# Will this change to a Trainium2 kernel pass its check?

The kernel runs 3 model parts in a row (gemma, jetmoe, whisper) on the 8 cores of one Trainium2 chip. It is written with Tile and Bass and kept as a source tree under src/, which a build step joins into one file. The check builds it, runs it in the instruction-level simulator with the race detector on, and compares the outputs with a reference. The source before the change passes.

## The change

~~~diff
--- a/src/common/plan.py
+++ b/src/common/plan.py
@@ -81,6 +81,7 @@
 BANKS = {
     "gemma": {
         "xT": (0, 1, 6),
+        "xT_late": (2, 3, 6),
         "k": 2,
         "v": 3,
         "q": (4, 5),
@@ -89,8 +90,8 @@
         "pT": 1,
         "mix": 7,
         "g_a2": 0,
-        "g_m2": 4,
-        "y": (2, 3),
+        "g_m2": 7,
+        "y": (4, 5, 7, 7),
         "row_y": 1,
         "row_x": 7,
         "row_z": 0,
--- a/src/gemma/attention.py
+++ b/src/gemma/attention.py
@@ -40,6 +40,6 @@
     for h in range(2):
         pairs = [(k.v[j // 2][:, h, j % 2, :], pT[:, P * i : P * i + P]) for i, j in enumerate(keys)]
         accumulate(nc, mix[:, h, :], pairs)
-    k.last_mix = copy(nc, ACT, k.mix[t][:], mix[:])
+    copy(nc, ACT, k.mix[t][:], mix[:])
     k.ex.everyone(k.mixT[t][:], k.mix[t][:], **slots(2)).wait()
 
--- a/src/gemma/loads.py
+++ b/src/gemma/loads.py
@@ -24,11 +24,13 @@
     tables = [(k.rot_raw[:, i], by_tile(ins[name])) for i, name in enumerate(("cos", "sin"))]
     wk, wv, wq = by_row(k.wk, "w_k", 6), by_row(k.wv, "w_v", 6), by_row(k.wq, "w_q", 3)
     wo = in_steps(k.wo, by_tile(ins["w_o"]), 2)
-    loads = [x(0), x(1), wk, Load([k.rot_raw], tables), wv, x(2), x(3), wq, wo]
-    loads += [main_rows(k, "w_gate", 0, 2), rest(k, "w_gate")]
-    k.stream.section("gemma_first", loads, window=[(8, 8)])
+    loads, window = [x(0), x(1), wk, Load([k.rot_raw], tables), wv], [(8, 8)]
+    for more, in_flight in (([wq, x(2), x(3), wo], 5), ([main_rows(k, "w_gate", 0, 2)], 3), ([rest(k, "w_gate")], 8)):
+        window.append((sum(len(load.pieces) for load in loads), in_flight))
+        loads += more
+    k.stream.section("gemma_first", loads, window=window)
 def load_first_up(k, after):
-    k.stream.section("gemma_up0", [main_rows(k, "w_up", 0, 2), rest(k, "w_up")], after=after, window=[(0, 3), (N_CORES, 8)])
+    k.stream.section("gemma_up0", [main_rows(k, "w_up", 0, 2), rest(k, "w_up")], after=after, window=[(0, 4), (N_CORES, 8)])
 def main_rows(k, name, g, step):
     w = k.w_all[name, g]
     dst = w[:].rearrange("p (R j) c -> p R j c", j=2)
--- a/src/gemma/mlp.py
+++ b/src/gemma/mlp.py
@@ -17,8 +17,7 @@
     for m in range(6):
         name, j = NAMES[m // 3], m % 3
         accumulate(nc, ps[name][:, j, :], hidden_pairs(k, name, g, t, j))
-        if m % 3:
-            yield
+        yield
     r2, h = spread_scale(k, t), k.hid_mine[n % len(k.hid_mine)]
     scratch = k.gate[:], k.gelu[i][:], k.up[i][:]
     gated(nc, AF.Gelu_apprx_tanh, h[:], ps["w_gate"][:], ps["w_up"][:], r2, scratch)
--- a/src/gemma/oproj.py
+++ b/src/gemma/oproj.py
@@ -27,7 +27,9 @@
     k.column = by_core(k, DVE, k.nc.vector, dict(column=lambda rank: COLS * rank))["column"]
 def residual(k, t):
     r = scale(k, t, "y")
+    yield
     scaled_sum(k.nc, k.x1[:, t, :], k.yg[t][:], r, k.x[t][:, bass.ds(k.column, COLS)])
+    yield
     square_sum(k.nc, k.x1[:, t, :], k.mine[t][:, 1:2], k.junk[:], ROOT_D)
 def mlp_input(k, t):
     nc, x1 = k.nc, k.x1[:, t, :]
--- a/src/gemma/order_attention.py
+++ b/src/gemma/order_attention.py
@@ -2,7 +2,7 @@
 from src.common.types import ACT, DVE, P
 from src.gemma.attention import attend, make_mask
 from src.gemma.config import KD, NT
-from src.gemma.loads import load_attention, load_first_up, load_gains, load_gate_up
+from src.gemma.loads import load_attention, load_first_up, load_gains
 from src.gemma.oproj import column_register, mlp_input, output_projection, residual, share
 from src.gemma.plan import open_early, place_attention, place_loads, place_mlp
 from src.gemma.qkv import (
@@ -39,84 +39,77 @@
     rot0, k.rot1 = rotary_tables(k, 0), rotary_tables(k, 1)
     run(rot0, 1)
     run(project_v(k, 0))
-    transpose_x(k, 2, (0, 1), DVE)
-    transpose_x(k, 2, (2,), ACT)
     run(rot0)
-    transpose_x(k, 3, (0, 1), DVE)
-    transpose_x(k, 3, (2,), ACT)
-    input_stats(k, 2)
-    input_stats(k, 3)
-    run(project_k(k, 1))
-    run(rotate_k(k, 0))
-    input_scale(k, 1)
-    run(project_v(k, 1))
-    run(k.rot1, 1)
 def gains(k):
     k.g_a2 = make_row_gain(k, "work", "g_a2", 0)
     k.g_m2 = make_row_gain(k, "keep", "g_m2", 1)
     k.gm = make_gain(k, "work", "gm", k.gm_raw[:], [P, 2])
     k.gr = make_gain(k, "work", "gr", k.gr_raw[:], [16, 2])
-def attention(k):
-    q0, q1, q2, q3 = (project_q(k, t) for t in range(NT))
+def first_tiles(k):
+    q0, q1, k.q2, k.q3 = (project_q(k, t) for t in range(NT))
     a0, a1, k.a2, k.a3 = (attend(k, t) for t in range(NT))
-    k1 = rotate_k(k, 1)
+    run(q0, 5)
+    run(rotate_k(k, 0))
     run(q0)
-    run(q1, 1)
-    run(k.rot1)
-    run(q1, 1)
+    run(q1, 2)
     run(a0, 1)
     run(q1, 2)
-    run(a0, 1)
-    run(q2, 1)
-    run(a0, 1)
+    run(a0, 2)
     run(q1)
-    run(q2, 1)
     run(a0)
-    run(q2, 1)
+    transpose_x(k, 2, (0,), DVE)
     run(a1, 1)
+    transpose_x(k, 2, (1,), DVE)
+    run(a1, 1)
+    transpose_x(k, 2, (2,), ACT)
+    run(a1, 1)
+    transpose_x(k, 3, (0,), DVE)
+    run(a1)
+    transpose_x(k, 3, (1,), DVE)
+    input_stats(k, 2)
+    transpose_x(k, 3, (2,), DVE)
+def output(k):
+    o0, o1, k.o2, k.o3 = (output_projection(k, t) for t in range(NT))
+    r0, r1, *others = (residual(k, t) for t in range(NT))
+    k1, v1 = project_k(k, 1), project_v(k, 1)
+    run(o0, 3)
     run(k1, 1)
-    run(q2, 1)
-    run(a1, 1)
+    share(k, 0, "y")
     run(k1)
-    run(q2, 1)
-    run(q3, 3)
-    run(a1, 1)
-    run(q2)
-    run(q3, 1)
-    run(a1)
-    run(q3)
+    input_stats(k, 3)
+    gains(k)
+    run(o0)
+    run(o1, 2)
+    input_scale(k, 1)
+    run(k.rot1, 1)
+    run(o1, 1)
+    run(v1, 1)
+    run(k.q2, 1)
+    share(k, 1, "y")
+    run(r0, 1)
+    run(k.rot1)
+    run(v1)
+    run(r0, 1)
+    run(k.q2, 2)
+    mlp_input(k, 0)
+    load_first_up(k, k.last_x1T)
+    run(r0)
+    run(k.q2, 2)
+    run(rotate_k(k, 1))
+    run(k.q2)
+    run(o1)
+    run(k.q3, 2)
+    run(r1, 2)
+    run(k.a2, 1)
+    run(k.q3, 3)
+    mlp_input(k, 1)
+    run(k.a2, 1)
+    run(k.q3)
     run(k.a2, 1)
     run(k.a3, 1)
-    run(k.a2, 1)
-    run(k.a3, 1)
-def output(k):
-    o0, o1, k.o2, k.o3 = (output_projection(k, t) for t in range(NT))
-    run(o0, 3)
     run(k.a2)
-    share(k, 0, "y")
-    run(k.a3, 1)
-    run(k.a3)
-    load_first_up(k, k.last_mix)
-    gains(k)
-    run(o0)
-    run(o1, 3)
-    k.warm(3, 5)
-    share(k, 1, "y")
-    residual(k, 0)
-    run(k.o2, 1)
-    mlp_input(k, 0)
-    run(o1)
-    run(k.o2, 2)
-    k.warm(3, 5)
-    share(k, 2, "y")
-    residual(k, 1)
-    run(k.o3, 1)
-    mlp_input(k, 1)
-    load_gate_up(k, 1, k.last_x1T, step=2, window=[(0, 4)])
-    run(k.o2)
-    share(k, 0, "x")
-    run(k.o3, 2)
+    k.residuals = (r1, *others)
 def attention_half(k):
-    for part in (begin, project, attention, output):
+    for part in (begin, project, first_tiles, output):
         part(k)
 
--- a/src/gemma/order_mlp.py
+++ b/src/gemma/order_mlp.py
@@ -3,49 +3,69 @@
 from src.gemma.down import down, output_columns
 from src.gemma.loads import load_down, load_gate_up
 from src.gemma.mlp import gate_up, gate_up_pipeline, send_hidden
-from src.gemma.oproj import mlp_input, mlp_scale, residual, share
+from src.gemma.oproj import mlp_input, mlp_scale, share
 from src.gemma.plan import place_hidden
 def first_units(k):
     k.hid = {}
     s0, s1, s2, s3 = (mlp_scale(k, t) for t in range(NT))
     u0, u1, u2, u3 = (gate_up(k, 0, t, t) for t in range(NT))
+    r1, r2, r3 = k.residuals
+    run(u0, 1)
+    run(k.a3, 1)
+    run(u0, 1)
+    run(k.a3, 1)
+    run(u0, 1)
+    run(k.a3)
+    load_gate_up(k, 1, k.last_x1T, step=2, window=[(0, 4)])
+    run(r1)
+    share(k, 0, "x")
+    run(u1, 1)
+    share(k, 1, "x")
+    run(u1, 1)
+    run(s0, 1)
+    run(u1, 1)
+    run(s0)
+    run(k.o2, 3)
+    run(s1, 1)
+    run(u0, 1)
+    share(k, 2, "y")
+    run(k.o2)
+    run(s1)
+    run(k.o3, 3)
     run(u0, 1)
     share(k, 3, "y")
     run(k.o3)
-    share(k, 1, "x")
     run(u0, 1)
-    residual(k, 2)
+    run(r2, 2)
     run(u1, 1)
     mlp_input(k, 2)
-    run(s0, 1)
+    run(r2)
+    run(u0)
     run(u1, 1)
-    run(s0)
-    residual(k, 3)
-    run(u0, 1)
+    run(r3, 2)
+    run(u1, 1)
+    mlp_input(k, 3)
+    run(r3)
+    run(u1)
     share(k, 2, "x")
-    mlp_input(k, 3)
-    run(s1, 1)
-    run(u0, 1)
-    run(s1)
-    run(u0)
+    run(u2, 1)
     share(k, 3, "x")
-    run(u1, 2)
+    run(u2, 1)
     place_hidden(k, range(NT))
     k.ex.settle()
     k.ex_hid = k.net.open(k.hid.values(), sends=12, lanes=5)
     load_gate_up(k, 2)
     load_down(k, "wo", 8)
-    send_hidden(k, 0, 0, 0)
+    run(s2, 1)
     run(u2, 1)
-    run(s2, 1)
-    run(u1)
-    send_hidden(k, 0, 1, 1)
-    run(u2, 1)
+    run(u3, 1)
     run(s2)
-    run(u2, 2)
     run(s3, 1)
+    for t in range(2):
+        send_hidden(k, 0, t, t)
     run(u3, 1)
     run(s3)
+    run(u3, 1)
     run(u2)
     send_hidden(k, 0, 2, 2)
     run(u3)
--- a/src/gemma/qkv.py
+++ b/src/gemma/qkv.py
@@ -24,7 +24,7 @@
     src = k.x[t][:].rearrange("p (m k) -> p k m", k=KD)
     xT, cols = k.xT[t // 2], slice(P * (t % 2), P * (t % 2) + P)
     for g in groups:
-        ps = k.map.bank("xT", [P, 6, P], BF16, turn=g)
+        ps = k.map.bank("xT" if t < 2 else "xT_late", [P, 6, P], BF16, turn=g)
         turn(k.nc, k.const.ident, [(ps[:, j, :], src[:, 6 * g + j, :]) for j in range(6)])
         six = slice(6 * g, 6 * g + 6)
         evacuate_scaled(k.nc, engine, xT[:, six, cols], ps[:], k.ga[:, six])
~~~

## Review

The change moves PSUM banks, load order, residual yields and the schedule of the gemma half. Which banks does src/common/plan.py give each gemma name, and which turns do the tuples in BANKS give?

~~~text
$ cat -n src/common/plan.py | sed -n '80,159p'
80	PLAN = {"all": _ALL, "gemma": _GEMMA, "jetmoe": _JETMOE, "whisper": _WHISPER}
81	BANKS = {
82	    "gemma": {
83	        "xT": (0, 1, 6),
84	        "k": 2,
85	        "v": 3,
86	        "q": (4, 5),
87	        "rot": 7,
88	        "scores": (6, 0),
89	        "pT": 1,
90	        "mix": 7,
91	        "g_a2": 0,
92	        "g_m2": 4,
93	        "y": (2, 3),
94	        "row_y": 1,
95	        "row_x": 7,
96	        "row_z": 0,
97	        "sum_y": 0,
98	        "sum_x": 6,
99	        "sum_z": 0,
100	        "x1T": 0,
101	        "r2": 6,
102	        "w_gate": (4, 2),
103	        "w_up": (5, 3),
104	        "w_gate_section": (0, 2, 4),
105	        "w_up_section": (1, 3, 5),
106	        "y2": (6, 7),
107	    },
108	    "jetmoe": {
109	        "route": 5,
110	        "weigh": 4,
111	        "all": tuple(range(N_BANKS)),
112	        "x_turned": (6, 0),
113	        "shared": (0, 0, 6, 0),
114	        "shared_turned": (6, 7),
115	        "shared_rows": (6, 7),
116	        "gathered": (1, 2, 3, 4, 5, 7),
117	        "dense": (1, 2, 3, 6),
118	        "cut": ({"vector": 0, "scalar": 1}, {"vector": 2, "scalar": 3}, {"vector": 4}, {"scalar": 5}),
119	        "turned": ((6, 7), (6, 7), (6, 7), (6, 7)),
120	        "sums": ({"vector": 0, "scalar": 1}, {"vector": 2, "scalar": 3}, {"vector": 2}, {"scalar": 3}),
121	    },
122	    "whisper": {
123	        "hT": (7, 5),
124	        "x_own": 4,
125	        "qk": 6,
126	        "v": 7,
127	        "qkT": 5,
128	        "qkcT": 7,
129	        "self_scores": (6, 5, 7),
130	        "self_pT": 6,
131	        "self_mix": 5,
132	        "memT": (0, 1),
133	        "kv": (2, 3, 4),
134	        "kv_last": (6, 7),
135	        "columns": (5, 6),
136	        "gram": 7,
137	        "cq_rows": 0,
138	        "cq_gb": 5,
139	        "cq": 7,
140	        "cqT": 7,
141	        "cqcT": 5,
142	        "cross_scores": (0, 3),
143	        "cross_pT": (0, 1, 3, 4),
144	        "norm": 0,
145	        "cross_mix": (2, 5),
146	        "up_rows": (0, 1),
147	        "upgb": 4,
148	        "x2T": 7,
149	        "up": (0, 1, 2, 3, 4),
150	        "spread3": 6,
151	        "down": (7, 5, 0),
152	        "reduce": 4,
153	    },
154	}
~~~

Lines 82 to 107 list the gemma banks. Hazards now in view: y at banks 4, 5, 7, 7 against w_gate, w_up, q and rot; xT_late at 2, 3 against k and v. In src/gemma/qkv.py, how do project_k, project_v, project_q, rotate_k and transpose_x yield, which bank and engine does each use, and which tiles does each read?

~~~text
$ cat -n src/gemma/qkv.py | sed -n '1,77p'
1	from src.common.matmul import accumulate, accumulate_in_steps, copy, evacuate_scaled, turn
2	from src.common.norms import rsqrt, square_sum
3	from src.common.order import run
4	from src.common.spread import spread_row
5	from src.common.types import ACT, AF, ALU, BF16, DVE, F32, P
6	from src.gemma.config import COLS, EPS, KD, ROOT_D
7	def load_tables(k):
8	    k.nc.scalar.activation(out=k.junk[:, 0:1], in_=k.const.ones32[:, 0:1], func=AF.Exp)
9	def make_gain(k, region, name, raw, shape):
10	    gain = k.map.tile(region, name, shape, F32)
11	    k.nc.vector.tensor_scalar_add(gain[:], raw, 1.0)
12	    return gain
13	def make_row_gain(k, region, name, i):
14	    ps = k.map.bank(name, [P, COLS])
15	    spread_row(k, ps[:], k.g2_raw[:, i, :])
16	    return make_gain(k, region, name, ps[:], [P, COLS])
17	def input_stats(k, t):
18	    square_sum(k.nc, k.x[t][:], k.sx[:, t : t + 1], k.junk_x[:], ROOT_D)
19	def input_scale(k, u):
20	    two = slice(2 * u, 2 * u + 2)
21	    k.nc.gpsimd.tensor_scalar_add(k.sx_eps[:, two], k.sx[:, two], EPS)
22	    rsqrt(k, k.ra[:, two], k.sx_eps[:, two])
23	def transpose_x(k, t, groups, engine):
24	    src = k.x[t][:].rearrange("p (m k) -> p k m", k=KD)
25	    xT, cols = k.xT[t // 2], slice(P * (t % 2), P * (t % 2) + P)
26	    for g in groups:
27	        ps = k.map.bank("xT", [P, 6, P], BF16, turn=g)
28	        turn(k.nc, k.const.ident, [(ps[:, j, :], src[:, 6 * g + j, :]) for j in range(6)])
29	        six = slice(6 * g, 6 * g + 6)
30	        evacuate_scaled(k.nc, engine, xT[:, six, cols], ps[:], k.ga[:, six])
31	def project_k(k, u):
32	    ps = k.map.bank("k", [P, 256])
33	    yield from accumulate_in_steps(k.nc, ps[:], [(k.wk[:, kk, :], k.xT[u][:, kk, :]) for kk in range(KD)], (8,))
34	    copy(k.nc, DVE, k.k_mine[u][:], ps[:])
35	    k.ex.both(lambda parity: (k.k_raw[u][:, parity, :], k.k_mine[u][:])).wait()
36	def project_v(k, u):
37	    ps = k.map.bank("v", [P, 2, P])
38	    for i in range(2):
39	        tokens = slice(P * i, P * i + P)
40	        accumulate(k.nc, ps[:, i, :], [(k.xT[u][:, kk, tokens], k.wv[:, kk, :]) for kk in range(KD)])
41	        if i == 0:
42	            yield
43	    evacuate_scaled(k.nc, ACT, k.v_mine[u][:], ps[:], k.ra[:, 2 * u : 2 * u + 2])
44	    k.ex.both(lambda parity: (k.v[u][:, parity, :, :], k.v_mine[u][:])).wait()
45	def project_q(k, t):
46	    ps = k.map.bank("q", [P, 2, P], turn=t)
47	    tokens = slice(P * (t % 2), P * (t % 2) + P)
48	    for h in range(2):
49	        pairs = [(k.wq[:, kk, P * h : P * h + P], k.xT[t // 2][:, kk, tokens]) for kk in range(KD)]
50	        yield from accumulate_in_steps(k.nc, ps[:, h, :], pairs, (8, 17))
51	    raw = k.q_raw[t % 2]
52	    copy(k.nc, ACT, raw[:], ps[:])
53	    yield
54	    run(rotate(k, k.qT[t][:], raw[:], slice(P * t, P * t + P), k.tmp_q))
55	def rotary_tables(k, u):
56	    nc = k.nc
57	    for i in range(2):
58	        for t in (2 * u, 2 * u + 1):
59	            nc.vector.tensor_scalar_mul(k.rot[:, i, t, :], k.rot_raw[:, i, t, :], k.ra[:, t : t + 1])
60	    yield
61	    ps = k.map.bank("rot", [P, 2, 256], BF16)
62	    moves = [(ps[:, i, P * t : P * t + P], k.rot[:, i, 2 * u + t, :]) for i in range(2) for t in range(2)]
63	    turn(nc, k.const.ident, moves)
64	    cols = slice(256 * u, 256 * u + 256)
65	    copy(nc, DVE, k.cs[:, 0, cols], ps[:, 0, :])
66	    copy(nc, DVE, k.cs[:, 2, cols], ps[:, 1, :])
67	    nc.vector.tensor_scalar_mul(k.cs[:, 1, cols], ps[:, 1, :], -1.0)
68	def rotate(k, out, raw, cols, tmp):
69	    nc, shape = k.nc, list(raw.shape)
70	    a, b = tmp[0][:], tmp[1][:]
71	    nc.vector.tensor_tensor(out=a, in0=raw, in1=k.cs[:, 0:1, cols].to_broadcast(shape), op=ALU.mult)
72	    for h in range(2):
73	        nc.vector.tensor_tensor(out=b[:, h, :], in0=raw[:, 1 - h, :], in1=k.cs[:, 1 + h, cols], op=ALU.mult)
74	    yield
75	    nc.vector.tensor_tensor(out=out, in0=a, in1=b, op=ALU.add)
76	def rotate_k(k, u):
77	    return rotate(k, k.kT[u][:], k.k_raw[u][:], slice(256 * u, 256 * u + 256), k.tmp_k)
~~~

Next is src/gemma/attention.py. How many times does attend yield, and which k and v tiles does it read for each t?

~~~text
$ cat -n src/gemma/attention.py | sed -n '1,44p'
1	from src.common.constants import select
2	from src.common.exchange import slots
3	from src.common.matmul import accumulate, copy, turn_out
4	from src.common.norms import divide_rows, exponentials
5	from src.common.types import ACT, AF, ALU, DVE, P
6	from src.gemma.config import BIG, CAP, NEG, SCORE
7	def make_mask(k):
8	    k.mask = k.map.tile("work", "mask", [P, 3, P])
9	    k.nc.gpsimd.memset(k.mask[:], 0.0)
10	    select(k.nc, k.mask[:, 0, :], ALU.is_ge, NEG, -1, -1, 1)
11	    select(k.nc, k.mask[:, 2, :], ALU.is_ge, NEG, 0, 1, -1)
12	def attend(k, t):
13	    nc = k.nc
14	    first = max(t - 2, 0)
15	    keys = list(range(first, t + 1))
16	    n = P * len(keys)
17	    s = k.map.bank("scores", [P, n], turn=t)
18	    for u in sorted({j // 2 for j in keys}):
19	        mine = [j for j in keys if j // 2 == u]
20	        lo, count = mine[0], len(mine)
21	        at = slice(P * (lo % 2), P * (lo % 2) + P * count)
22	        out = s[:, P * (lo - first) : P * (lo - first + count)]
23	        accumulate(nc, out, [(k.qT[t][:, h, :], k.kT[u][:, h, at]) for h in range(2)])
24	    i = t % 2
25	    th, p, pT, st = (k.att[i][f"{name}{i}"] for name in ("th", "p", "pT", "st"))
26	    th, p = th[:, 0:n], p[:, 0:n]
27	    nc.scalar.activation(out=th, in_=s[:], func=AF.Tanh, scale=SCORE)
28	    mask = k.mask[:, 3 - len(keys) :, :].rearrange("p a b -> p (a b)")
29	    nc.vector.tensor_tensor_reduce(
30	        out=th, in0=th, in1=mask, scale=-CAP, scalar=BIG, op0=ALU.add, op1=ALU.min, accum_out=st[:, 0:1]
31	    )
32	    yield
33	    exponentials(nc, p, th, st[:, 0:1], -1.0, st[:, 1:2])
34	    divide_rows(nc, p, st[:, 1:2], st[:, 2:3])
35	    yield
36	    pT = pT[:, 0:n]
37	    turn_out(k, "pT", DVE, pT, [p[:, P * i : P * i + P] for i in range(len(keys))])
38	    yield
39	    mix = k.map.bank("mix", [P, 2, P])
40	    for h in range(2):
41	        pairs = [(k.v[j // 2][:, h, j % 2, :], pT[:, P * i : P * i + P]) for i, j in enumerate(keys)]
42	        accumulate(nc, mix[:, h, :], pairs)
43	    k.last_mix = copy(nc, ACT, k.mix[t][:], mix[:])
44	    k.ex.everyone(k.mixT[t][:], k.mix[t][:], **slots(2)).wait()
~~~

Next is src/gemma/oproj.py. How many times does output_projection yield, what do share, residual, mlp_input and mlp_scale read and write, and which bank does the turn of y pick?

~~~text
$ cat -n src/gemma/oproj.py | sed -n '1,49p'
1	import concourse.bass as bass
2	from src.common.exchange import slots, stacked
3	from src.common.matmul import accumulate_in_steps, copy, evacuate_scaled, scaled_sum, turn
4	from src.common.norms import rsqrt_of_rows, share_as_rows, square_sum
5	from src.common.registers import by_core
6	from src.common.spread import diagonal, sum_rows
7	from src.common.types import ALU, BF16, DVE, N_CORES, P
8	from src.gemma.config import COLS, EPS, ROOT_D
9	def landed_rows(t):
10	    return slice(32 * t, 32 * t + 2 * N_CORES)
11	def share(k, t, n):
12	    i, block = "yxz".index(n), k.ex_out if n == "z" else k.ex
13	    rows, landing = k.row[n][32 * t : 32 * t + 2, :], k.rows[n][landed_rows(t), :]
14	    share_as_rows(k, block, "row_" + n, k.mine[t][:, i : i + 1], k.parts[n][t][:], rows, landing)
15	def output_projection(k, t):
16	    nc = k.nc
17	    y = k.map.bank("y", [P, COLS], turn=t)
18	    pairs = [(k.mixT[t][:, i // 2, i % 2, :], k.wo[:, i, :]) for i in range(16)]
19	    yield from accumulate_in_steps(nc, y[:], pairs, (7, 15))
20	    square_sum(nc, y[:], k.mine[t][:, 0:1], k.junk[:], ROOT_D)
21	    yield
22	    nc.vector.tensor_tensor(out=k.yg[t][:], in0=y[:], in1=k.g_a2[:], op=ALU.mult)
23	def scale(k, t, n):
24	    i, ones = 2 * "yxz".index(n), k.const.ones[landed_rows(t), 0:1]
25	    return rsqrt_of_rows(k, "sum_" + n, k.rows[n][landed_rows(t), :], ones, EPS, k.r[t][:, i : i + 2])
26	def column_register(k):
27	    k.column = by_core(k, DVE, k.nc.vector, dict(column=lambda rank: COLS * rank))["column"]
28	def residual(k, t):
29	    r = scale(k, t, "y")
30	    scaled_sum(k.nc, k.x1[:, t, :], k.yg[t][:], r, k.x[t][:, bass.ds(k.column, COLS)])
31	    square_sum(k.nc, k.x1[:, t, :], k.mine[t][:, 1:2], k.junk[:], ROOT_D)
32	def mlp_input(k, t):
33	    nc, x1 = k.nc, k.x1[:, t, :]
34	    main, rest = (x1[:, cols].rearrange("p (m j) -> p j m", j=2) for cols in (slice(0, 256), slice(256, 288)))
35	    ps = k.map.bank("x1T", [P, 4, P], BF16)
36	    turn(nc, k.const.ident, [(ps[:, j, :], main[:, j, :]) for j in range(2)])
37	    turn(nc, k.const.ident, [(ps[0:16, 2 + j, :], rest[:, j, :]) for j in range(2)])
38	    a, b = k.x1T[t]
39	    evacuate_scaled(nc, DVE, a[:], ps[:, 0:2, :], k.gm[:])
40	    landing = k.h_main[t][:].rearrange("p (R j) q -> p R j q", j=2)
41	    k.ex.everyone(landing, a[:], **slots(2)).wait()
42	    k.last_x1T = evacuate_scaled(nc, DVE, b[:], ps[0:16, 2:4, :], k.gr[:])
43	    k.ex.everyone(k.h_rest[t][:], b[:], **stacked(2)).wait()
44	def mlp_scale(k, t):
45	    diagonal(k, k.diag[:], scale(k, t, "x"))
46	    yield
47	    ps = k.map.bank("r2", [P, P])
48	    sum_rows(k, ps[:], k.diag[:])
49	    copy(k.nc, DVE, k.r2[:, t, :], ps[:])
~~~

Next is src/gemma/mlp.py. How does gate_up yield once the condition on m is gone, and which banks does it pick by turn?

~~~text
$ cat -n src/gemma/mlp.py | sed -n '1,47p'
1	from src.common.exchange import slots
2	from src.common.matmul import accumulate
3	from src.common.steps import critical, gated
4	from src.common.types import AF, P
5	from src.gemma.config import KD
6	NAMES = ("w_gate", "w_up")
7	def hidden_pairs(k, name, g, t, j):
8	    f = P * (3 * g + j)
9	    w = k.w_all[name, g][:, :, P * j : P * j + P]
10	    main = [(w[:, kk, :], k.h_main[t][:, kk, :]) for kk in range(16)]
11	    return main + [(k.w_rest[name][:, kk - 16, f : f + P], k.h_rest[t][:, kk - 16, :]) for kk in range(16, KD)]
12	def spread_scale(k, t):
13	    return k.r2[:, t : t + 1, :].to_broadcast([P, 3, P])
14	def gate_up(k, g, t, n):
15	    nc, i = k.nc, n % 2
16	    ps = {name: k.map.bank(name, [P, 3, P], turn=n) for name in NAMES}
17	    for m in range(6):
18	        name, j = NAMES[m // 3], m % 3
19	        accumulate(nc, ps[name][:, j, :], hidden_pairs(k, name, g, t, j))
20	        if m % 3:
21	            yield
22	    r2, h = spread_scale(k, t), k.hid_mine[n % len(k.hid_mine)]
23	    scratch = k.gate[:], k.gelu[i][:], k.up[i][:]
24	    gated(nc, AF.Gelu_apprx_tanh, h[:], ps["w_gate"][:], ps["w_up"][:], r2, scratch)
25	def gate_up_pipeline(k, g, t, n):
26	    nc, i, (pe, dve, act) = k.nc, n % 2, k.sems.steps()
27	    ps = {name: k.map.bank(name + "_section", [P, 3, P], turn=n) for name in NAMES}
28	    gelu, up, h = k.gelu[i], k.up[i], k.hid_mine[n % len(k.hid_mine)]
29	    read = [*(k.w_all[name, g] for name in NAMES), *k.w_rest.values(), k.h_main[t], k.h_rest[t]]
30	    done = {
31	        (pe, 2): read,
32	        (dve, 1): [ps["w_gate"]],
33	        (dve, 2): [ps["w_up"], k.r2],
34	        (act, 1): [k.gate],
35	        (dve, 3): [gelu, up, h],
36	    }
37	    r2 = spread_scale(k, t)
38	    with critical(k, f"gate_up{n}", done):
39	        for name in NAMES:
40	            for j in range(3):
41	                last = accumulate(nc, ps[name][:, j, :], hidden_pairs(k, name, g, t, j))
42	            last.then_inc(pe, 1)
43	        scratch = k.gate[:], gelu[:], up[:]
44	        gated(nc, AF.Gelu_apprx_tanh, h[:], ps["w_gate"][:], ps["w_up"][:], r2, scratch, (pe, dve, act))
45	def send_hidden(k, g, t, n):
46	    src = k.hid_mine[n % len(k.hid_mine)]
47	    k.ex_hid.everyone(k.hid[t, g][:], src[:], **slots(2)).wait()
~~~

Next is src/gemma/loads.py. Which pieces does each load hold, and which after and window arguments does each section get?

~~~text
$ cat -n src/gemma/loads.py | sed -n '1,54p'
1	from src.common.stream import Load, as_row, by_partition, by_tile, in_steps, whole
2	from src.common.types import N_CORES, P
3	from src.gemma.config import COLS, D, FC
4	def load_gains(k):
5	    ins = k.ins
6	    small = [(k.ga_raw[:], by_partition(ins["g_a"]))]
7	    small += [(k.g2_raw[:, i], as_row(ins[name])) for i, name in enumerate(("g_a2", "g_m2"))]
8	    small.append((k.gm_raw[:], by_partition(ins["g_m"][0:256])))
9	    small.append((k.gr_raw[:], ins["g_m"][256:288].rearrange("(i j) -> i j", j=2)))
10	    k.stream.aside(k.nc.scalar, small)
11	def rest(k, which):
12	    w, pieces = k.w_rest[which], []
13	    for r in range(N_CORES):
14	        rows = k.ins[which][COLS * r + 256 : COLS * (r + 1), :].rearrange("(i j) c -> i j c", j=2)
15	        pieces.append((w[16 * r : 16 * r + 16, :, 0:FC], rows))
16	    return Load([w], pieces)
17	def load_attention(k):
18	    ins = k.ins
19	    def by_row(tile, name, step):
20	        return in_steps(tile, by_partition(ins[name]), step)
21	    def x(t):
22	        rows = ins["x"][P * t : P * t + P, :]
23	        return Load([k.x[t]], [(k.x[t][:, c : c + 768], rows[:, c : c + 768]) for c in range(0, D, 768)])
24	    tables = [(k.rot_raw[:, i], by_tile(ins[name])) for i, name in enumerate(("cos", "sin"))]
25	    wk, wv, wq = by_row(k.wk, "w_k", 6), by_row(k.wv, "w_v", 6), by_row(k.wq, "w_q", 3)
26	    wo = in_steps(k.wo, by_tile(ins["w_o"]), 2)
27	    loads = [x(0), x(1), wk, Load([k.rot_raw], tables), wv, x(2), x(3), wq, wo]
28	    loads += [main_rows(k, "w_gate", 0, 2), rest(k, "w_gate")]
29	    k.stream.section("gemma_first", loads, window=[(8, 8)])
30	def load_first_up(k, after):
31	    k.stream.section("gemma_up0", [main_rows(k, "w_up", 0, 2), rest(k, "w_up")], after=after, window=[(0, 3), (N_CORES, 8)])
32	def main_rows(k, name, g, step):
33	    w = k.w_all[name, g]
34	    dst = w[:].rearrange("p (R j) c -> p R j c", j=2)
35	    src = k.ins[name].rearrange("(R q) c -> R q c", q=COLS)[:, 0:256, 384 * g : 384 * (g + 1)]
36	    src = src.rearrange("R (p j) c -> p R j c", j=2)
37	    cuts = [(slice(r, r + step), j) for r in range(0, N_CORES, step) for j in range(2)]
38	    return Load([w], [(dst[:, rs, j, :], src[:, rs, j, :]) for rs, j in cuts])
39	def load_gate_up(k, g, after=None, step=N_CORES, window=()):
40	    k.map.free(f"w{g}")
41	    for name in ("w_gate", "w_up"):
42	        k.w_all[name, g] = k.map.tile(f"w{g}", f"{name}{g}", [P, 16, 384])
43	    loads = [main_rows(k, name, g, step) for name in ("w_gate", "w_up")]
44	    k.stream.section(f"gemma_gate_up{g}", loads, after=after, window=window)
45	def load_down(k, region, count, old=None):
46	    k.map.free(old or region)
47	    rows = k.ins["w_down"].rearrange("(n i p) c -> n p i c", p=P, i=2)
48	    loads = []
49	    for _ in range(count):
50	        n = len(k.w_down) // 2
51	        w = k.map.tile(region, f"w_down{n}", [P, 2, COLS])
52	        k.w_down += [w[:, 0, :], w[:, 1, :]]
53	        loads.append(whole(w, rows[n]))
54	    k.stream.section(f"gemma_down{len(k.w_down)}", loads)
~~~

Next is src/gemma/plan.py. Where are the x, k, v, q, mix, mixT, yg, x1 and x1T tiles placed in SBUF?

~~~text
$ cat -n src/gemma/plan.py | sed -n '1,76p'
1	from src.common.arena import Space
2	from src.common.types import F32, N_CORES, P
3	from src.gemma.config import COLS, D, FC, HD, KD, NG, NT, T
4	def place_loads(k):
5	    m: Space = k.map
6	    k.ga_raw = m.tile("work", "ga_raw", [P, KD])
7	    k.rot_raw = m.tile("w1", "rot_raw", [P, 2, NT, P])
8	    k.x = [m.tile("hid0", f"x{t}", [P, D]) for t in range(NT)]
9	    k.wq = m.tile("hid2", "wq", [P, KD, HD])
10	    k.wk = m.tile("hid2", "wk", [P, KD, P])
11	    k.wv = m.tile("hid2", "wv", [P, KD, P])
12	    k.wo = m.tile("wo", "wo", [P, 16, COLS])
13	    k.g2_raw = m.tile("w1", "g2_raw", [1, 2, COLS])
14	    k.gm_raw = m.tile("work", "gm_raw", [P, 2])
15	    k.gr_raw = m.tile("work", "gr_raw", [16, 2])
16	    k.w_all, k.w_rest, k.w_down = {}, {}, []
17	    for name in ("w_gate", "w_up"):
18	        k.w_rest[name] = m.tile("wr", f"{name}_rest", [P, 2, FC + 16])
19	        k.w_all[name, 0] = m.tile("w0", f"{name}0", [P, 16, 384])
20	def place_attention(k):
21	    m = k.map
22	    k.xT = [m.tile("hid1", f"xT{u}", [P, KD, 256]) for u in range(2)]
23	    k.mixT = [m.tile("hid3", f"mixT{t}", [P, N_CORES, 2, P]) for t in range(NT)]
24	    k.cs = m.tile("w1", "cs", [P, 3, T])
25	    k.rot = m.tile("w1", "rot", [P, 2, NT, P])
26	    k.k_mine = [m.tile("w2", f"k_mine{u}", [P, 256]) for u in range(2)]
27	    k.v_mine = [m.tile("w2", f"v_mine{u}", [P, 2, P]) for u in range(2)]
28	    k.k_raw = [m.tile("w1", f"k_raw{u}", [P, 2, 256]) for u in range(2)]
29	    k.kT = [m.tile("w1", f"kT{u}", [P, 2, 256]) for u in range(2)]
30	    k.v = [m.tile("w1", f"v{u}", [P, 2, 2, P]) for u in range(2)]
31	    k.tmp_k = [m.tile("w1", f"tmp_k{i}", [P, 2, 256]) for i in range(2)]
32	    k.tmp_q = [m.tile("w1", f"tmp_q{i}", [P, 2, P]) for i in range(2)]
33	    k.q_raw = [m.tile("w1", f"q_raw{i}", [P, 2, P]) for i in range(2)]
34	    k.qT = [m.tile("w2", f"qT{t}", [P, 2, P]) for t in range(NT)]
35	    k.mix = [m.tile("w2", f"mix{t}", [P, 2, P]) for t in range(NT)]
36	    k.att = [
37	        m.tiles("w2", [(f"th{i}", [P, 384], F32), (f"p{i}", [P, 384]), (f"pT{i}", [P, 384])])
38	        | m.tiles("work", [(f"st{i}", [P, 8], F32)])
39	        for i in range(2)
40	    ]
41	    k.yg = [m.tile("w2", f"yg{t}", [P, COLS], F32) for t in range(NT)]
42	    k.junk = m.tile("keep", "junk", [P, COLS])
43	    k.junk_x = m.tile("w2", "junk_x", [P, D])
44	    k.sx, k.sx_eps, k.ra = (m.tile("work", name, [P, NT], F32) for name in ("sx", "sx_eps", "ra"))
45	def place_mlp(k):
46	    m = k.map
47	    k.h_main = [m.tile("h2", f"h_main{t}", [P, 16, P]) for t in range(NT)]
48	    k.h_rest = [m.tile("h2", f"h_rest{t}", [P, 2, P]) for t in range(NT)]
49	    k.row = {n: m.tile("work", f"row_{n}", [P, P]) for n in "yx"}
50	    k.rows = {n: m.tile("work", f"rows_{n}", [P, P]) for n in "yx"}
51	    k.parts = {n: [m.tile("work", f"parts_{n}{t}", [P, 2]) for t in range(NT)] for n in "yx"}
52	    k.mine = [m.tile("keep", f"mine{t}", [P, 8], F32) for t in range(NT)]
53	    k.r = [m.tile("keep", f"roots{t}", [P, 8], F32) for t in range(NT)]
54	    k.x1 = m.tile("keep", "x1_mine", [P, NT, COLS])
55	    k.x1T = [(m.tile("work", f"x1T{t}", [P, 2, P]), m.tile("work", f"x1r{t}", [16, 2, P])) for t in range(NT)]
56	    k.r2 = m.tile("work", "r2", [P, NT, P], F32)
57	    k.diag = m.tile("work", "diag", [P, P], F32)
58	    k.gate = m.tile("work", "gate", [P, 3, P], F32)
59	    k.gelu = [m.tile("work", f"gelu{i}", [P, 3, P]) for i in range(2)]
60	    k.up = [m.tile("work", f"up{i}", [P, 3, P]) for i in range(2)]
61	    k.hid_mine = [m.tile("work", f"hid_mine{i}", [P, 3, P]) for i in range(5)]
62	def open_early(k):
63	    landing = [*k.k_raw, *k.v, *k.mixT, *k.rows.values(), *k.h_main, *k.h_rest]
64	    k.ex = k.net.open(landing, sends=24, lanes=6)
65	def place_hidden(k, tiles):
66	    for t in tiles:
67	        k.map.free(f"hid{t}")
68	        k.hid.update({(t, g): k.map.tile(f"hid{t}", f"hid{t}{g}", [P, N_CORES, 3, P]) for g in range(NG)})
69	def place_output(k):
70	    m = k.map
71	    m.free("h2", "w2", "wr")
72	    k.y2 = [m.tile("mine", f"y2_{i}", [P, COLS], F32) for i in range(2)]
73	    k.row["z"], k.rows["z"] = (m.tile("mine", name, [P, P]) for name in ("row_z", "rows_z"))
74	    k.parts["z"] = [m.tile("mine", f"parts_z{t}", [P, 2]) for t in range(NT)]
75	    k.out_all = [m.tile("rows", f"out{t}", [P, N_CORES, COLS]) for t in range(NT)]
76	    k.ex_out = k.net.open([k.rows["z"], *k.out_all], sends=8, lanes=8)
~~~

Next is src/common/stream.py. How does section order its loads, and what does a window entry of start and in-flight count mean?

~~~text
$ cat -n src/common/stream.py | sed -n '1,73p'
1	from dataclasses import dataclass
2	from src.common.order import start_after
3	from src.common.steps import critical
4	from src.common.types import P
5	N_SEMS = 24
6	@dataclass
7	class Load:
8	    tiles: list
9	    pieces: list
10	def by_partition(ap):
11	    rest = " ".join("abc"[: len(ap.shape) - 1])
12	    return ap.rearrange(f"(p k) {rest} -> p k {rest}", p=P)
13	def by_tile(ap):
14	    rest = " ".join("abc"[: len(ap.shape) - 1])
15	    return ap.rearrange(f"(t p) {rest} -> p t {rest}", p=P)
16	def as_row(ap):
17	    return ap.rearrange("(o n) -> o n", o=1)
18	def in_steps(tile, src, step):
19	    return Load([tile], [(tile[:, i : i + step], src[:, i : i + step]) for i in range(0, tile.shape[1], step)])
20	def whole(tile, src):
21	    return Load([tile], [(tile[:], src)])
22	class Stream:
23	    def __init__(self, tc, sems):
24	        self.tc, self.nc, self.sems = tc, tc.nc, sems
25	        self.turns = sems.many("load", N_SEMS)
26	        self.began = sems.one("stream_began")
27	        self.turn = 0
28	    def _listed(self, load, counts, done):
29	        for dst, src in load.pieces:
30	            sem = self.turns[self.turn % N_SEMS]
31	            self.turn += 1
32	            counts[sem] = counts.get(sem, 0) + 16
33	            done.setdefault((sem, counts[sem]), []).extend(load.tiles)
34	            yield sem, counts[sem], dst, src
35	    def section(self, name, loads, after=None, window=()):
36	        done, queue = self.listed(loads)
37	        with critical(self, name, done) as section:
38	            if after is not None:
39	                start_after(self.tc, section, after)
40	            if (self.began, 1) in done:
41	                self.nc.sync.nop().then_inc(self.began, 1)
42	            self.issue(queue, window)
43	    def listed(self, loads):
44	        counts, done, queue = {}, {}, []
45	        for load in loads:
46	            if isinstance(load, Load):
47	                queue.extend(self._listed(load, counts, done))
48	            else:
49	                done.setdefault((self.began, 1), []).extend(load.listed())
50	                queue.append(load)
51	        return done, queue
52	    def issue(self, queue, window):
53	        sync, landed = self.nc.sync, []
54	        for item in queue:
55	            if not isinstance(item, tuple):
56	                item.load(sync)
57	                continue
58	            sem, value, dst, src = item
59	            in_flight = [n for first, n in window if len(landed) >= max(first, n)]
60	            if in_flight:
61	                sync.wait_ge(*landed[-in_flight[-1]])
62	            if len(landed) >= N_SEMS:
63	                sync.wait_ge(*landed[-N_SEMS])
64	            sync.dma_start(out=dst, in_=src).then_inc(sem, 16)
65	            landed.append((sem, value))
66	    def behind(self, pieces, earlier):
67	        for n, (dst, src) in enumerate(pieces):
68	            load = self.nc.sync.dma_start(out=dst, in_=src)
69	            if n == 0:
70	                start_after(self.tc, load.ins, earlier)
71	    def aside(self, engine, pieces):
72	        for dst, src in pieces:
73	            engine.dma_start(out=dst, in_=src)
~~~

The PSUM timeline read from the four gemma files leaves one live user per bank in program order if the yields count as written. Still open: yield counts, load semaphores. How many yields does accumulate_in_steps give for (8,), (8, 17) and (7, 15), and which bank does turn_out take?

~~~text
$ cat -n src/common/matmul.py | sed -n '1,50p'
1	from src.common.types import ACT, AF, ALU, BF16, DVE
2	def accumulate(nc, out, pairs, first=True, last=True):
3	    for i, (lhsT, rhs) in enumerate(pairs):
4	        mm = nc.tensor.matmul(out, lhsT, rhs, start=first and i == 0, stop=last and i == len(pairs) - 1)
5	    return mm
6	def accumulate_in_steps(nc, out, pairs, cuts):
7	    for i, (lhsT, rhs) in enumerate(pairs):
8	        nc.tensor.matmul(out, lhsT, rhs, start=i == 0, stop=i == len(pairs) - 1)
9	        if i in cuts:
10	            yield
11	def product(nc, out, lhsT, rhs, **how):
12	    return nc.tensor.matmul(out, lhsT, rhs, start=True, stop=True, **how)
13	def copy(nc, engine, out, in_):
14	    return nc.vector.tensor_copy(out, in_) if engine == DVE else nc.scalar.copy(out=out, in_=in_)
15	def affine(nc, engine, out, in_, gain, bias=None):
16	    if engine == ACT and bias is None:
17	        return nc.scalar.mul(out, in_, gain)
18	    if engine == ACT:
19	        return nc.scalar.activation(out=out, in_=in_, func=AF.Identity, scale=gain, bias=bias)
20	    if bias is None:
21	        return nc.vector.tensor_scalar_mul(out, in_, gain)
22	    return nc.vector.tensor_scalar(out=out, in0=in_, scalar1=gain, scalar2=bias, op0=ALU.mult, op1=ALU.add)
23	def scaled_sum(nc, out, in_, scalar, addend):
24	    return nc.vector.scalar_tensor_tensor(out=out, in0=in_, scalar=scalar, in1=addend, op0=ALU.mult, op1=ALU.add)
25	def turn(nc, ident, moves):
26	    for dst, src in moves:
27	        n = src.shape[0]
28	        last = nc.tensor.transpose(dst, src, ident[0:n, 0:n])
29	    return last
30	def evacuate_scaled(nc, engine, dst, src, gain):
31	    if engine == DVE:
32	        each = gain.rearrange("p (n o) -> p n o", o=1).to_broadcast(list(src.shape))
33	        return nc.vector.tensor_tensor(out=dst, in0=src, in1=each, op=ALU.mult)
34	    for n in range(src.shape[1]):
35	        last = affine(nc, engine, dst[:, n, :], src[:, n, :], gain[:, n : n + 1])
36	    return last
37	def turn_out(k, bank, engine, dst, blocks, dtype=BF16):
38	    p, n = blocks[0].shape
39	    ps = k.map.bank(bank, [n, len(blocks), p], dtype)
40	    turn(k.nc, k.const.ident, [(ps[:, i, :], block) for i, block in enumerate(blocks)])
41	    return copy(k.nc, engine, dst, ps[:].rearrange("n b p -> n (b p)") if len(dst.shape) == 2 else ps[:])
42	class Accumulators:
43	    def __init__(self, per_bank, width, stride):
44	        self.per_bank, self.width, self.stride = per_bank, width, stride
45	    def one(self, banks, n):
46	        at = (n % self.per_bank) * self.stride
47	        return banks[n // self.per_bank][:, at : at + self.width]
48	    def of_bank(self, bank, count):
49	        sums = bank[:, 0 : count * self.stride].rearrange("p (a s) -> p a s", s=self.stride)
50	        return sums[:, :, 0 : self.width]
~~~

Load semaphores are open: sections restart their counts at 0 in src/common/stream.py while turns run on. How does critical order the semaphores of a section?

~~~text
$ cat -n src/common/steps.py | sed -n '1,19p'
1	from src.common.types import ALU, as_ap
2	def critical(k, name, done):
3	    return k.tc.tile_critical(name=name, done={key: [as_ap(tile) for tile in tiles] for key, tiles in done.items()})
4	def step(engine, waits, issue, raises=None):
5	    for sem, value in waits:
6	        engine.wait_ge(sem, value)
7	    done = issue()
8	    return done if raises is None else done.then_inc(raises, 1)
9	def gated(nc, func, out, gate, up, scale, scratch, sems=None):
10	    scaled, active, other = scratch
11	    pe, dve, act = sems or (None, None, None)
12	    def behind(*waits):
13	        return waits if sems else ()
14	    def multiply(waits, dst, a, b):
15	        step(nc.vector, waits, lambda: nc.vector.tensor_tensor(out=dst, in0=a, in1=b, op=ALU.mult), dve)
16	    multiply(behind((pe, 1)), scaled, gate, scale)
17	    step(nc.scalar, behind((dve, 1)), lambda: nc.scalar.activation(out=active, in_=scaled, func=func), act)
18	    multiply(behind((pe, 2)), other, up, scale)
19	    multiply(behind((act, 1), (dve, 2)), out, active, other)
~~~

One hazard is firm: windows 8, 5, 3 let sync skip waits for pieces 6, 7, 8, 29, 30, and the counts restart per section. What the pages on Tile add is open. Which pages in docs speak of tile_critical with done, of semaphore counts carried from one section to the next, and of clears?

~~~text
$ grep -rnE 'tile_critical|critical section|done=|rebase|sem_clear|manual_dep' docs
(library or docs, not printed)
~~~

The search pointed to docs/trainium-docs/programming-models/02-tile.md lines 118 to 178: in sections with done=, values count from the section's entry and sections may share a semaphore. Does that page say what makes a semaphore safe to reuse when earlier increments in a section were not waited for?

~~~text
$ cat -n docs/trainium-docs/programming-models/02-tile.md | sed -n '133,180p'
(library or docs, not printed)
~~~

For sections with done=, the Tile page, line 157, holds an increment of a listed semaphore back while the count of the section before is still short (line 174 excepts increments from other cores), so a wait skipped in one load section is made up before the next one's increments; inside one, stream.py line 63 covers reuse. The block that k.net.open leaves open now spans mlp_scale and u2 before the first send_hidden; that stays open.

## Verdict

1. The change moves PSUM banks, reorders first loads, splits residual and gate_up, and delays k/v of half 1.
2. PSUM, previously y on 2/3: y 0 (bank 4) and y 1 (bank 5) are read before q2 and q3 start; q2 and q3 are copied before u0 takes 4 and 5. y 2 and y 3 follow each other on 7, after the row_x of share(k, 0, "x") and share(k, 1, "x"). xT_late takes 2, 3, 6 after project_k(k, 0), project_v(k, 0) and scores 0. g_m2 is read before rot1. matmul.py lines 6 to 10 confirm the yield counts.
3. Values: rot1, rotate_k(1) and v1 precede a2; every share "x" follows its residual's third step; s0 and s1 precede the ends of u0 and u1.
4. Load semaphores weigh most: shrinking windows skip waits for pieces 6, 7, 8, 29, 30. stream.py line 63 still guards reuse inside the section; by 02-tile.md line 157, with done=, this core's increments of a listed semaphore are held back while the section before is short of its count. This point is closed.
5. SBUF: load_gate_up(1) frees w1 after a3; place_hidden frees hid0 to hid3 after r3, q3 and o3. Settling still precedes w2's reuse.
6. Open: mlp_scale inside the open ex_hid block. It likely holds, since ex already spans ordinary work before its first send.

Forecast: passes.

## The check

~~~text
tile_stack_gemma_jetmoe_whisper_b.py: 50 modules, 3309 lines
Relative error of output 0 in the simulator: 7.878e-03
Relative error of output 1 in the simulator: 8.922e-03
Relative error of output 2 in the simulator: 1.004e-02
1 passed
~~~

## What the pass rests on

The check passed, so the point left open in the verdict did not fire; why is not shown. The wait in stream.py line 63 was redundant under the single window of 8 and now guards wk pieces 6, 7, 8. Does lib/concourse/race_detector.pyi speak of SemaphoreRace, or of the order of two DMAs of one queue?

~~~text
$ grep -rnE 'SemaphoreRace|[Ss]emaphore.*race|in order|FIFO|same queue' lib/concourse/race_detector.pyi
(library or docs, not printed)
~~~

Open for the pages on the chip is whether two DMAs from nc.sync can finish out of order, so that a later increment meets an earlier wait. Which lines in docs speak of DMA completion order or of SemaphoreRace?

~~~text
$ grep -rnE 'SemaphoreRace|out of order|complete in order|finish in order|completion order' docs
(library or docs, not printed)
~~~

The search pointed to docs/trainium-docs/engines/05-dma-engines.md lines 97 and 425. What do the pages say of one semaphore that takes increments from two transfers that nothing orders?

~~~text
$ grep -rnE '[Rr]ace detector.*(semaphore|increment)|(semaphore|increment).*race detector|(two|both|several) DMAs.*semaphore' docs
(library or docs, not printed)
~~~

The search pointed to docs/trainium-docs/engines/05-dma-engines.md line 152: with two transfers in flight on one semaphore, a wait can pass before the first has landed. Does the changed kernel report a SemaphoreRace when a windowed section loses the wait at stream.py line 63?

The wait in src/common/stream.py lines 62 and 63 makes sync wait for the 24th last piece before it reuses that piece's semaphore. The step of the window from 8 to 5 at piece 14 skips the waits for pieces 6, 7 and 8, which load wk; pieces 30, 31 and 32 of wo raise the same semaphores. Without that wait nothing in the section orders the two increments, so the wait of project_k for wk can be met by increments of a wo piece, likely reported as SemaphoreRace.

~~~diff
--- a/src/common/stream.py
+++ b/src/common/stream.py
@@ -59,7 +59,7 @@
             in_flight = [n for first, n in window if len(landed) >= max(first, n)]
             if in_flight:
                 sync.wait_ge(*landed[-in_flight[-1]])
-            if len(landed) >= N_SEMS:
+            if len(landed) >= N_SEMS and not window:
                 sync.wait_ge(*landed[-N_SEMS])
             sync.dma_start(out=dst, in_=src).then_inc(sem, 16)
             landed.append((sem, value))
~~~

Semaphore race: the race detector likely stops the run with SemaphoreRace on a load semaphore that a wk piece and a wo piece of gemma_first share, likely the one of pieces 6 and 30.

~~~text
tile_stack_gemma_jetmoe_whisper_b.py: 50 modules, 3309 lines
Relative error of output 0 in the simulator: 7.878e-03
Relative error of output 1 in the simulator: 8.922e-03
Relative error of output 2 in the simulator: 1.004e-02
1 passed
~~~

The kernel passed without that wait and showed no SemaphoreRace; the verdict's weight on stream.py line 63 is not borne out by this check. Another new choice is the split residual: does share of x fail when it precedes the third step of r1?

The change splits residual in src/gemma/oproj.py into three steps, and the last alone writes column 1 of k.mine[t] through square_sum. In first_units of src/gemma/order_mlp.py the line run(r1) stands ahead of share(k, 1, "x"), whose split reads that column on DVE. In that written order the write comes before the read. With run(r1) behind the share, the read of column 1 of k.mine[1] comes first and finds bytes that nothing has written, since output_projection writes column 0.

~~~diff
--- a/src/gemma/order_mlp.py
+++ b/src/gemma/order_mlp.py
@@ -17,10 +17,10 @@
     run(u0, 1)
     run(k.a3)
     load_gate_up(k, 1, k.last_x1T, step=2, window=[(0, 4)])
-    run(r1)
     share(k, 0, "x")
     run(u1, 1)
     share(k, 1, "x")
+    run(r1)
     run(u1, 1)
     run(s0, 1)
     run(u1, 1)
~~~

Bad read: the simulator likely stops with an uninitialized read of the gemma mine1 tile, at the tensor_copy in split, src/common/spread.py line 9, called from share for x of tile 1.

~~~text
tile_stack_gemma_jetmoe_whisper_b.py: 50 modules, 3309 lines
E   concourse.bass_interp.WorkerFailure: Worker process crashed during simulation: 1 (exit code 1), 2 (exit code 1), 5 (exit code 1), 6 (exit code 1), 7 (exit code 1), 8 (exit code 1)
E   Worker 1 raised RuntimeError: Attempt to read data for sbuf tensor gemma_mine1_189 (id: 93) accessed memory that's uninitialized [len(self.mem_ids) = 427]
E   caused by RuntimeError: in instruction I-1900: OpDebugInfo(OpDebugInfoData { op_name: None, tensorizer_id: None, filename: Some("tile_stack_gemma_jetmoe_whisper_b.py"), lineno: Some(774), bass_funcname: Some("common_spread__split"), kernel_name: Some("test_tile_stack_gemma_jetmoe_whisper_b:timed_kernel"), 
E   (The other workers' errors are in this exception's `raised`, and on stderr.)
1 failed
~~~

## Why

The change splits residual in src/gemma/oproj.py into three steps, and the third writes column 1 of k.mine[t], which share for "x" reads. In first_units, run(r1) stands ahead of share(k, 1, "x"). The second try moved it behind, and the run stopped on an uninitialized read of gemma_mine1 in split. That bears out this order for tile 1; no run isolates the new PSUM banks or the load windows.

The first try slipped in holding that without line 63 of src/common/stream.py nothing in the section ordered the increments of pieces 6 and 30: the check passed, and line 61 still made sync wait for pieces 9 to 25 before piece 30. The runs do not isolate what held.

In these runs, share of "x" for tile 1 held where its residual's square_sum was written first, and failed where share came first.

Read before the verdict: src/common/plan.py:80-159, src/gemma/qkv.py:1-77, src/gemma/attention.py:1-44, src/gemma/oproj.py:1-49, src/gemma/mlp.py:1-47, src/gemma/loads.py:1-54, src/gemma/plan.py:1-76, src/common/stream.py:1-73, src/common/matmul.py:1-50, src/common/steps.py:1-19, docs/trainium-docs/programming-models/02-tile.md:133-180.
